# Will this change to a Trainium2 kernel pass its check?

The kernel runs 3 model parts in a row (ditl, santa, persimmon) on the 8 cores of one Trainium2 chip. It is written with Tile and Bass and kept as a source tree under src/, which a build step joins into one file. The check builds it, runs it in the instruction-level simulator with the race detector on, and compares the outputs with a reference. The source before the change passes.

## The change

~~~diff
--- a/src/common/env.py
+++ b/src/common/env.py
@@ -5,6 +5,7 @@
         self.tc, self.nc, self.ins, self.outs, self.arena = tc, tc.nc, ins, outs, arena
         self.sems = [[tc.alloc_semaphore(f"{e}{i}") for e in ENGINES] for i in range(2)]
         self.stream = self.consts = self.pid = None
+        self.later = []
         self.y0_all = self.nc.dram_tensor("y0_all", [8, 128, 1024], BF16)
         self.y1 = [self.nc.dram_tensor(f"y1_{g}", [4, 8, 48, 512], BF16) for g in range(2)]
 
--- a/src/common/exchange.py
+++ b/src/common/exchange.py
@@ -22,7 +22,7 @@
         to = peers[rank]
         cc.remote_dma(dst[rank], src, remote_sem=cc.sems[slot], pid=to.peer_pid, routing_id=to.peer_routing_id, dma_engine_mask=to.peer_dma_mask)
         if rank == 0 and sends:
-            cc.wait_inc(cc.sems[slot], sends * sum(p.peer_dma_mask.bit_count() for p in peers), acquire=[whole])
+            cc.wait_inc(cc.sems[slot], sends * sum(p.peer_dma_mask.bit_count() for p in peers), acquire=whole if isinstance(whole, list) else [whole])
 def from_core_7(env, cc, slot, dst, src):
     for arm in env.tc.SwitchCoreId([mybir.EngineType.Pool], n=128):
         rank = arm.logical % CORES
--- a/src/santa/ffn.py
+++ b/src/santa/ffn.py
@@ -24,12 +24,12 @@
         env.stream.go(nc.tensor)
         s.free(s.pe, h2s, *ws)
         s.free(s.act, getattr(m, f"hid{g}{part}"), m.cols)
-def down(env, m, g, nb, between=None):
+def down(env, m, g, nb, i, between=None):
     nc, a, hids = env.nc, env.arena, [getattr(m, f"hid{g}{i}") for i in range(4)]
     part = getattr(m, f"part{g}{nb % (4, 3)[g]}")
     ws = [env.stream.get(f"b_down{j}") for j in range(4)]
-    with section(env, f"b_down{g}{nb}", nb % 2) as s:
-        groups = Groups(env, s, (6, 7) if nb % 2 == 0 else (7, 6))
+    with section(env, f"b_down{g}{nb}", i % 2) as s:
+        groups = Groups(env, s, (6, 7) if i % 2 == 0 else (7, 6))
         for t in range(3):
             def matmuls(bank):
                 for k in range(cfg.HID):
@@ -43,23 +43,27 @@
         s.free(s.pe, *hids, *ws)
         s.free(s.act, part)
     return part
-def add_up(env, m, g, nb, which, b, stats=None):
-    nc, a, fold, rows = env.nc, env.arena, env.consts.fold, slice(64 * (nb // 2), 64 * (nb // 2) + 48)
-    z, ps, cols = getattr(m, f"z{nb}"), env.arena.bank(b), slice(nb % 2 * 512, nb % 2 * 512 + 512)
-    y, x1 = (m.ya, m.yb)[nb % 2], (m.x10, m.x11)[g]
-    with section(env, f"b_sum{g}{nb}", which) as s:
+def add_up(env, m, g, nbs, which, b, stats=None, go=False):
+    nc, a, pair = env.nc, env.arena, nbs[0] % 2
+    fold, ps, cols = env.consts.fold[:].rearrange("p t f -> p (t f)"), a.bank(b), slice(512 * pair, 512 * pair + 512)
+    zs, y, x1 = [getattr(m, f"z{nb}") for nb in nbs], (m.ya, m.yb)[pair], (m.x10, m.x11)[g]
+    rows = slice(0, 128) if len(nbs) == 2 else slice(64 * (nbs[0] // 2), 64 * (nbs[0] // 2) + 64)
+    with section(env, f"b_sum{g}{nbs[0]}", which) as s:
         for t in range(3):
-            last = nc.tensor.matmul(ps[rows], fold[:, t, :], z[:, t, :], start=t == 0, stop=t == 2)
-        if g == 0 and nb == 3:
+            f = fold[:, 48 * t : min(48 * t + 64, 144)]
+            for nb, z in zip(nbs, zs):
+                at = 64 * (nb // 2)
+                last = nc.tensor.matmul(ps[at : at + f.shape[1]], f, z[:, t, :], start=t == 0 and nb == nbs[0], stop=t == 2, skip_group_check=True)
+        if go:
             env.stream.go(nc.tensor)
         nc.vector.wait_ge(s.pe.sem, s.pe.up(last))
         n = s.dve.up(nc.vector.tensor_tensor(out=y[rows], in0=ps[rows], in1=x1[rows, cols], op=ADD))
         s.free(s.dve, *a.banks(b))
         if stats is not None:
             nc.vector.wait_ge(s.dve.sem, n)
-            s.dve.up(nc.vector.bn_stats(out=stats[rows, 6 * (nb % 2) : 6 * (nb % 2) + 6], in_=y[rows]))
+            s.dve.up(nc.vector.bn_stats(out=stats[rows, 6 * pair : 6 * pair + 6], in_=y[rows]))
             s.free(s.dve, stats)
-        s.free(s.pe, z, fold)
+        s.free(s.pe, *zs, env.consts.fold)
         s.free(s.dve, y, x1)
-    return y[rows]
+    return [y[64 * (nb // 2) : 64 * (nb // 2) + 48] for nb in nbs]
 
--- a/src/santa/layer.py
+++ b/src/santa/layer.py
@@ -83,78 +83,74 @@
         ffn.up(env, m, 1, 3, env.b_up)
         env.stream.pause()
         out.add_bias(env, m, 0, 4)
-def down(env, cc, slot, g, nb, between=None, then=None):
+def down(env, cc, slot, g, nb, i, between=None, then=None):
     m = env.santa
-    part = ffn.down(env, m, g, nb, between)
+    part = ffn.down(env, m, g, nb, i, between)
     if then:
         then(env)
     exchange.scatter(cc, slot, getattr(m, f"z{nb}")[:], part[:], "R (S i) t f -> S (R i) t f", i=16)
     env.stream.sent(part)
-def add_up(env, cc, slot, g, nb, which, b=None, later=None, sends=1):
-    m, dst, whole = env.santa, env.y1[g][nb], env.y1[g][nb - sends + 1 : nb + 1] if sends > 1 else env.y1[g][nb]
-    y = ffn.add_up(env, m, g, nb, which, 4 + nb % 2 if b is None else b, env.persimmon.work if g else None)
-    send = lambda: exchange.to_core_0(env, cc, slot, [dst[r] for r in range(8)], y, whole, sends)
-    send() if later is None else later.append(send)
+def add_up(env, cc, slot, g, nbs, which, b, later=None, go=False):
+    for i, (nb, y) in enumerate(zip(nbs, ffn.add_up(env, env.santa, g, nbs, which, b, env.persimmon.work if g else None, go))):
+        n = len(nbs) if i == len(nbs) - 1 else 0
+        send = lambda cc, nb=nb, y=y, n=n: exchange.to_core_0(env, cc, slot, [env.y1[g][nb][r] for r in range(8)], y, [env.y1[g][k] for k in nbs], n)
+        send(cc) if later is None else later.append(send)
 def store(env, g, nb):
     cols = slice(nb * 512, (nb + 1) * 512)
     with exchange.on_core_0(env):
         env.nc.sync.dma_start(out=env.outs[1][384 * g : 384 * g + 384, cols].rearrange("(r i) f -> r i f", i=48), in_=env.y1[g][nb])
 def block_1(env):
     tc, m, stream = env.tc, env.santa, env.stream
-    landing = [m.z0[:], m.z1[:], m.z2[:], m.z3[:], env.y1[1][0:2]]
-    with tc.collective(replica_groups=ALL, shared_outs=landing, sems=6) as cc:
-        for nb in range(4):
-            down(env, cc, nb, 1, nb)
-            ditl.store(env, nb)
-            if nb:
-                persimmon.load_projection(env, nb - 1)
-            if nb > 1:
-                add_up(env, cc, 2 + nb, 1, nb - 2, nb % 2)
-def block_0(env):
-    tc, m, c, stream, later = env.tc, env.santa, env.persimmon, env.stream, []
-    with tc.collective(replica_groups=ALL, shared_outs=[c.hs[:], c.xr[:], env.y1[1][2:4], m.z0[:]], sems=5) as cc:
+    with tc.collective(replica_groups=ALL, shared_outs=[m.z0[:], m.z1[:], m.z2[:], m.z3[:]], sems=4) as cc:
+        for i, nb in enumerate(out.ORDER):
+            down(env, cc, i, 1, nb, i)
+            ditl.store(env, i)
+            if i:
+                persimmon.load_projection(env, i - 1)
         ffn.up(env, m, 0, 0, env.b_up)
         stream.pause()
         ditl.store(env, 4)
+        add_up(env, None, 1, 1, (0, 2), 1, 6, env.later)
+        add_up(env, None, 2, 1, (1, 3), 0, 7, env.later)
+def block_0(env):
+    tc, m, c, stream = env.tc, env.santa, env.persimmon, env.stream
+    with tc.collective(replica_groups=ALL, shared_outs=[c.hs[:], c.xr[:], env.y1[1][:, :, :, :], m.z0[:]], sems=5) as cc:
+        ffn.up(env, m, 0, 1, env.b_up, persimmon.level(env))
+        for send in env.later:
+            send(cc)
+        stream.pause()
         ditl.store(env, 5)
-        add_up(env, cc, 1, 1, 2, 1, 6, later)
-        ffn.up(env, m, 0, 1, env.b_up)
+        persimmon.load_values(env, (0,))
+        persimmon.norm(env)
+        persimmon.share(env, cc, 0, 4)
+        ffn.up(env, m, 0, 2, env.b_up)
         stream.pause()
-        persimmon.load_values(env, (0,))
         store(env, 1, 0)
-        add_up(env, cc, 2, 1, 3, 0, 7, later)
-        ffn.up(env, m, 0, 2, env.b_up, persimmon.level(env))
-        for send in later:
-            send()
+        store(env, 1, 2)
+        ffn.up(env, m, 0, 3, env.b_up)
         stream.pause()
         store(env, 1, 1)
-        persimmon.norm(env)
-        persimmon.share(env, cc, 0, 4)
-        ffn.up(env, m, 0, 3, env.b_up)
-        stream.pause()
-        store(env, 1, 2)
-        down(env, cc, 3, 0, 0, persimmon.project(env), persimmon.rotate)
+        down(env, cc, 3, 0, 0, 0, persimmon.project(env), persimmon.rotate)
         store(env, 1, 3)
         persimmon.load_values(env, (1, 2))
     landing = [m.z1[:], m.z2[:], m.z3[:], c.mixes[:], c.ys[:], env.y1[0][:, :, :, :]]
     with tc.collective(replica_groups=ALL, shared_outs=landing, sems=8) as cc:
-        down(env, cc, 0, 0, 1, persimmon.score(env))
+        down(env, cc, 0, 0, 2, 1, persimmon.score(env))
         persimmon.load_output(env)
         persimmon.maxima(env)
-        down(env, cc, 1, 0, 2, persimmon.exponents(env))
-        add_up(env, cc, 4, 0, 0, 1, sends=0)
-        down(env, cc, 2, 0, 3, persimmon.weigh(env))
+        down(env, cc, 1, 0, 1, 2, persimmon.exponents(env))
+        down(env, cc, 2, 0, 3, 3, persimmon.weigh(env))
         persimmon.weigh_rest(env)
         persimmon.mix(env, cc, 3)
-        add_up(env, cc, 4, 0, 1, 0, sends=2)
-        add_up(env, cc, 5, 0, 2, 1)
-        add_up(env, cc, 6, 0, 3, 0)
+        add_up(env, cc, 4, 0, (0, 2), 0, 4)
+        add_up(env, cc, 5, 0, (1,), 1, 5)
+        add_up(env, cc, 6, 0, (3,), 0, 4, go=True)
         warm.up(env, 5, 3, 1)
         persimmon.output(env, cc, 7)
         store(env, 0, 0)
+        store(env, 0, 2)
         stream.pause()
         store(env, 0, 1)
-        store(env, 0, 2)
         store(env, 0, 3)
         stream.close()
         persimmon.finish(env)
~~~

## Review

The change reorders the down projections of blocks 1 and 0 and merges add_up sums into pairs. Which files make up src/, and which of them hold the exchange and arena code that the change leans on?

~~~text
$ wc -l src/*
     1 src/NAME
   206 src/build.py
    28 src/common/arena.py
     6 src/common/bias.py
    15 src/common/columns.py
    58 src/common/consts.py
     9 src/common/env.py
    36 src/common/exchange.py
    18 src/common/groups.py
    55 src/common/norm.py
    26 src/common/section.py
    40 src/common/stream.py
    13 src/common/tokens.py
    15 src/common/types.py
    17 src/common/warm.py
     5 src/common/weights.py
    85 src/ditl/attention.py
     6 src/ditl/config.py
    54 src/ditl/ffn.py
    80 src/ditl/layer.py
    35 src/ditl/ln.py
    64 src/ditl/mod.py
    35 src/ditl/out.py
    72 src/ditl/pipeline.py
    48 src/ditl/plan.py
    94 src/ditl/qkv.py
    17 src/ditl/weights.py
    24 src/main.py
     5 src/persimmon/config.py
    22 src/persimmon/keys.py
    61 src/persimmon/layer.py
    27 src/persimmon/ln.py
    15 src/persimmon/out.py
    41 src/persimmon/plan.py
    25 src/persimmon/prepare.py
    21 src/persimmon/proj.py
    50 src/persimmon/rotate.py
    18 src/persimmon/scores.py
    28 src/persimmon/softmax.py
    54 src/persimmon/values.py
    13 src/persimmon/weights.py
    85 src/santa/attention.py
     5 src/santa/config.py
    64 src/santa/ffn.py
    39 src/santa/fold.py
   160 src/santa/layer.py
    55 src/santa/ln.py
    75 src/santa/out.py
    52 src/santa/plan.py
    58 src/santa/qkv.py
    13 src/santa/weights.py
    10 src/schedule.py
  2158 total
~~~

block_1 calls down for nb 0 to 3 in order before the change and out.ORDER after it. Does ffn.down use weights that depend on nb, and how does add_up write its bank before the change?

~~~text
$ cat -n src/santa/ffn.py | sed -n '1,64p'
1	from src.common.groups import Groups
2	from src.common.section import section
3	from src.common.types import ACT, ADD
4	from src.santa import config as cfg
5	def gelu(env, m, s, g, n, bank, bias):
6	    out = getattr(m, f"hid{g}{n // 2}")[:, n % 2, :].rearrange("p (t s i) -> p s t i", t=3, s=8)
7	    return env.nc.scalar.activation(out, bank[:, 0:384].rearrange("p (s t i) -> p s t i", s=8, t=3), ACT.Gelu_apprx_tanh, bias=m.cols[:, bias + n : bias + n + 1])
8	def up(env, m, g, part, bias, between=None):
9	    nc, a, h2s = env.nc, env.arena, (m.h2s0, m.h2s1)[g]
10	    ws = [env.stream.get(f"b_up{j}") for j in range(4)]
11	    with section(env, f"b_up{g}{part}", part % 2) as s:
12	        groups = Groups(env, s, (4, 5))
13	        for n in (2 * part, 2 * part + 1):
14	            def matmuls(bank):
15	                for k in range(cfg.KT):
16	                    last = nc.tensor.matmul(bank[:, 0:384], ws[k // 4][:, k % 4, n * 128 : (n + 1) * 128], h2s[:, :, k, :], start=k == 0, stop=k == cfg.KT - 1)
17	                return last
18	            groups.run(matmuls, (nc.scalar, s.act, lambda bank: [gelu(env, m, s, g, n, bank, bias)]))
19	            s.free(s.act, a.psum[4 + n % 2])
20	            if between and n % 2 == 0:
21	                between(s)
22	        if g == 0 and part == 3:
23	            nc.scalar.preload_act_table(ACT.Exp)
24	        env.stream.go(nc.tensor)
25	        s.free(s.pe, h2s, *ws)
26	        s.free(s.act, getattr(m, f"hid{g}{part}"), m.cols)
27	def down(env, m, g, nb, between=None):
28	    nc, a, hids = env.nc, env.arena, [getattr(m, f"hid{g}{i}") for i in range(4)]
29	    part = getattr(m, f"part{g}{nb % (4, 3)[g]}")
30	    ws = [env.stream.get(f"b_down{j}") for j in range(4)]
31	    with section(env, f"b_down{g}{nb}", nb % 2) as s:
32	        groups = Groups(env, s, (6, 7) if nb % 2 == 0 else (7, 6))
33	        for t in range(3):
34	            def matmuls(bank):
35	                for k in range(cfg.HID):
36	                    last = nc.tensor.matmul(bank, hids[k // 2][:, k % 2, t * 128 : (t + 1) * 128], ws[k // 2][:, k % 2, nb * 512 : (nb + 1) * 512], start=k == 0, stop=k == cfg.HID - 1)
37	                return last
38	            groups.run(matmuls, (nc.scalar, s.act, lambda bank: [nc.scalar.copy(part[:, t, :], bank)]))
39	            if between:
40	                between(s, t)
41	            s.free(s.act, a.psum[groups.banks[t % 2]])
42	        env.stream.go(nc.tensor)
43	        s.free(s.pe, *hids, *ws)
44	        s.free(s.act, part)
45	    return part
46	def add_up(env, m, g, nb, which, b, stats=None):
47	    nc, a, fold, rows = env.nc, env.arena, env.consts.fold, slice(64 * (nb // 2), 64 * (nb // 2) + 48)
48	    z, ps, cols = getattr(m, f"z{nb}"), env.arena.bank(b), slice(nb % 2 * 512, nb % 2 * 512 + 512)
49	    y, x1 = (m.ya, m.yb)[nb % 2], (m.x10, m.x11)[g]
50	    with section(env, f"b_sum{g}{nb}", which) as s:
51	        for t in range(3):
52	            last = nc.tensor.matmul(ps[rows], fold[:, t, :], z[:, t, :], start=t == 0, stop=t == 2)
53	        if g == 0 and nb == 3:
54	            env.stream.go(nc.tensor)
55	        nc.vector.wait_ge(s.pe.sem, s.pe.up(last))
56	        n = s.dve.up(nc.vector.tensor_tensor(out=y[rows], in0=ps[rows], in1=x1[rows, cols], op=ADD))
57	        s.free(s.dve, *a.banks(b))
58	        if stats is not None:
59	            nc.vector.wait_ge(s.dve.sem, n)
60	            s.dve.up(nc.vector.bn_stats(out=stats[rows, 6 * (nb % 2) : 6 * (nb % 2) + 6], in_=y[rows]))
61	            s.free(s.dve, stats)
62	        s.free(s.pe, z, fold)
63	        s.free(s.dve, y, x1)
64	    return y[rows]
~~~

What is out.ORDER, and does src/santa/out.py pair two sums in one bank in the way the changed add_up does?

~~~text
$ cat -n src/santa/out.py | sed -n '1,75p'
1	from src.common import bias
2	from src.common.section import section
3	from src.common.types import ADD
4	ORDER = (0, 2, 1, 3)
5	def load(env, m):
6	    halves = [env.ins[name][h : h + 1024] for name in ("santa_b_o", "santa_b_down") for h in (0, 1024)]
7	    bias.load(env.nc.sync, m.brow, halves)
8	def build(env, m):
9	    nc, c = env.nc, env.consts
10	    for lo in (0, 64):
11	        rows = slice(lo, lo + 64)
12	        wide = lambda t: t[rows, rows].unsqueeze(1).broadcast_to([64, 2, 64])
13	        nc.vector.tensor_scalar_mul(m.pairs32[rows].rearrange("p (b f) -> p b f", b=2), wide(c.ident32), 0.5)
14	        nc.vector.tensor_copy(m.pairs16[rows].rearrange("p (b f) -> p b f", b=2), wide(c.ident))
15	class Products:
16	    def __init__(self, env, m, g, banks):
17	        self.env, self.m, self.g, self.banks, self.at, self.busy = env, m, g, banks, 0, {}
18	    def run(self, s, n, dve=True):
19	        nc, m, g, w, mix = self.env.nc, self.m, self.g, self.env.stream.get("b_o"), (self.m.mix0, self.m.mix1)[self.g]
20	        for _ in range(n):
21	            nb, j, b = ORDER[self.at // 3], self.at % 3, self.banks[self.at % len(self.banks)]
22	            count, value, before = self.busy.get(b, (None, 0, None))
23	            if before is s:
24	                nc.tensor.wait_ge(count.sem, value)
25	            bank, part = self.env.arena.bank(b), getattr(m, f"po{g}{nb}")
26	            for h in range(2):
27	                last = nc.tensor.matmul(bank, mix[:, h, 128 * j : 128 * j + 128], w[:, h, 512 * nb : 512 * nb + 512], start=h == 0, stop=h == 1)
28	            eng, count, copy = ((nc.scalar, s.act, nc.scalar.copy), (nc.vector, s.dve, nc.vector.tensor_copy))[self.at % 2 and dve]
29	            eng.wait_ge(s.pe.sem, s.pe.up(last))
30	            self.busy[b] = (count, count.up(copy(part[:, j, :], bank)), s)
31	            s.free(count, part, self.env.arena.psum[b])
32	            self.at += 1
33	        s.free(s.pe, mix, w)
34	def products(env, p, n, which):
35	    with section(env, "b_out", which) as s:
36	        p.run(s, n)
37	def add(env, m, s, g, pair, x):
38	    nc, c, b = env.nc, env.consts, 4 + 2 * (1 - g) + pair
39	    ps, own, cols = env.arena.bank(b), slice(64 * g, 64 * g + 64), slice(512 * pair, 512 * pair + 512)
40	    nc.tensor.matmul(ps, m.pairs16[own], x[own, cols], start=True, stop=False, skip_group_check=True)
41	    halves = [(h, slice(64 * h, 64 * h + 48)) for h in range(2)]
42	    for h, rows in halves:
43	        nc.tensor.matmul(ps[rows], c.ones[32 * h : 32 * h + 1, 0:48], m.brow[32 * h : 32 * h + 1, cols], start=False, stop=False, skip_group_check=True)
44	    zs = [getattr(m, f"zo{g}{pair + 2 * h}") for h in range(2)]
45	    for t in range(3):
46	        for h, rows in halves:
47	            last = nc.tensor.matmul(ps[rows], c.fold[:, t, :], zs[h][:, t, :], start=False, stop=t == 2, skip_group_check=True)
48	    nc.vector.wait_ge(s.pe.sem, s.pe.up(last))
49	    n = s.dve.up(nc.vector.bn_stats(out=work(m, g)[:, 6 * pair : 6 * pair + 6], in_=ps))
50	    nc.scalar.wait_ge(s.dve.sem, n)
51	    x1 = (m.x10, m.x11)[g]
52	    s.act.up(nc.scalar.copy(x1[:, cols], ps))
53	    s.free(s.pe, m.pairs16, x, m.brow, c.ones, c.fold, *zs)
54	    s.free(s.dve, m.work)
55	    s.free(s.act, x1, *env.arena.banks(b))
56	def work(m, g):
57	    return m.work[:, 32 * g : 32 * g + 32]
58	def sums(env, m, g, pair, x, which):
59	    with section(env, "b_x1", which) as s:
60	        add(env, m, s, g, pair, x)
61	def add_bias(env, m, g, first, hold_pool=False):
62	    nc, a, c, x1 = env.nc, env.arena, env.consts, (m.x10, m.x11)[g]
63	    with section(env, "b_bd", 0) as s:
64	        for pair in range(2):
65	            b, cols = first + pair, slice(512 * pair, 512 * pair + 512)
66	            for h in range(2):
67	                p = slice(64 + 32 * h, 65 + 32 * h)
68	                last = nc.tensor.matmul(a.bank(b)[64 * h : 64 * h + 64], c.ones[p, 0:64], m.brow[p, cols], start=True, stop=True)
69	            nc.vector.wait_ge(s.pe.sem, s.pe.up(last))
70	            s.dve.up(nc.vector.tensor_tensor(out=x1[:, cols], in0=a.bank(b), in1=x1[:, cols], op=ADD))
71	            s.free(s.dve, *a.banks(b))
72	        if hold_pool:
73	            nc.gpsimd.wait_ge(s.pe.sem, s.pe.n)
74	        s.free(s.pe, m.brow, c.ones)
75	        s.free(s.dve, x1)
~~~

The change passes a list of landing parts as acquire to wait_inc and sends up to 16 messages on a slot. How do to_core_0 and scatter increment and wait in src/common/exchange.py?

~~~text
$ cat -n src/common/exchange.py | sed -n '1,36p'
1	from contextlib import contextmanager
2	from concourse import mybir
3	from concourse.replica_groups import get_cc_xor_peer_info
4	from src.common.types import CORES
5	class Due:
6	    total = {}
7	def _land(cc, slot, inc, wait, acquire, sources=()):
8	    key = (id(cc), slot)
9	    Due.total[key] = Due.total.get(key, 0) + inc
10	    if wait:
11	        cc.wait_inc(cc.sems[slot], Due.total.pop(key), acquire=acquire if isinstance(acquire, list) else [acquire], acquire_for_writing=list(sources))
12	def gather(cc, slot, dst, src, pattern, wait=True, acquire=None):
13	    inc = cc.remote_dma_broadcast_einops(dst, src, remote_sem=cc.sems[slot], repeat=pattern)
14	    _land(cc, slot, inc, wait, dst if acquire is None else acquire)
15	def scatter(cc, slot, dst, src, pattern, wait=True, acquire=None, **sizes):
16	    inc = cc.remote_dma_broadcast_einops(dst, src, remote_sem=cc.sems[slot], rearrange=pattern, sizes=sizes or None)
17	    _land(cc, slot, inc, wait, dst if acquire is None else acquire)
18	def to_core_0(env, cc, slot, dst, src, whole, sends=1):
19	    for arm in env.tc.SwitchCoreId([mybir.EngineType.Pool], n=128):
20	        rank = arm.logical % CORES
21	        peers = [get_cc_xor_peer_info(arm.logical - rank + r, r, node_id_4=arm.node_id_4) for r in range(CORES)]
22	        to = peers[rank]
23	        cc.remote_dma(dst[rank], src, remote_sem=cc.sems[slot], pid=to.peer_pid, routing_id=to.peer_routing_id, dma_engine_mask=to.peer_dma_mask)
24	        if rank == 0 and sends:
25	            cc.wait_inc(cc.sems[slot], sends * sum(p.peer_dma_mask.bit_count() for p in peers), acquire=[whole])
26	def from_core_7(env, cc, slot, dst, src):
27	    for arm in env.tc.SwitchCoreId([mybir.EngineType.Pool], n=128):
28	        rank = arm.logical % CORES
29	        peers = [get_cc_xor_peer_info(arm.logical - rank + 7, 7 ^ r, node_id_4=arm.node_id_4) for r in range(CORES)]
30	        for r, to in enumerate(peers if rank == 7 else ()):
31	            cc.remote_dma(dst, src(r), remote_sem=cc.sems[slot], pid=to.peer_pid, routing_id=to.peer_routing_id, dma_engine_mask=to.peer_dma_mask)
32	        cc.wait_inc(cc.sems[slot], peers[rank].peer_dma_mask.bit_count(), acquire=[dst])
33	@contextmanager
34	def on_core_0(env):
35	    with env.tc.If(env.pid == 0):
36	        yield
~~~

The changed add_up slices a.bank and frees a.banks. How does src/common/arena.py place tables and banks?

~~~text
$ cat -n src/common/arena.py | sed -n '1,28p'
1	from src.common.types import F32, KB, P
2	SLAB = 207 * KB
3	BANK = 512
4	class Arena:
5	    def __init__(self, nc, stack):
6	        self.nc = nc
7	        self.base = -(-nc.sbuf_base // 32) * 32
8	        self.slab = stack.enter_context(nc.sbuf_tensor("slab", [P, SLAB // 4], F32))
9	        assert nc.sbuf_base == self.base + SLAB
10	        pairs = [nc.alloc_psum_tensor(f"pair{i}", [P, 2, BANK], F32) for i in range(2)]
11	        self.psum = [pairs[0], pairs[0], pairs[1], pairs[1], *(nc.alloc_psum_tensor(f"bank{i}", [P, 1, BANK], F32) for i in range(4, 8))]
12	    def place(self, name, shape, dtype, at):
13	        size = 4 if dtype == F32 else 2
14	        for d in shape[1:]:
15	            size *= d
16	        assert at % 32 == 0 and at + size <= SLAB, (name, at, size)
17	        return self.nc.alloc_sbuf_tensor_at(name, list(shape), dtype, offset=self.base + at)
18	    def table(self, layer, rows):
19	        out = Table()
20	        for name, (shape, dtype, at) in rows.items():
21	            setattr(out, name, self.place(f"{layer}_{name}", shape, dtype, at))
22	        return out
23	    def bank(self, i, n=1):
24	        return self.psum[i][:, :, :] if n == 2 else self.psum[i][:, i % 2 if i < 4 else 0, :]
25	    def banks(self, *which):
26	        return list({id(self.psum[i]): self.psum[i] for i in which}.values())
27	class Table:
28	    pass
~~~

Hazards from the lines read: ffn.down and ORDER agree by nb, so weights stay whole; the second half of each paired bank gets no start at t 0 and may keep old sums (wrong values); slots 1 and 2 may miscount; Pool may block at block_0 entry. What does docs/ say that start does to a bank's other rows?

~~~text
$ grep -rnE 'start=|start flag|zero region|accumulat|skip_group_check|pending' docs
(library or docs, not printed)
~~~

The changed add_up flattens fold and slices it in steps of 48 columns with a width of at most 64. What shape does src/common/consts.py give fold, and what are its values?

~~~text
$ cat -n src/common/consts.py | sed -n '1,58p'
1	from concourse import mybir
2	from src.common.types import ADD, AX, BF16, F32, KB, P, POW
3	TABLE = {
4	    **{f"power{i}": ([P, 2], F32, 207 * KB - 256 + 32 * i) for i in range(5)},
5	    "ident": ([P, P], BF16, 0),
6	    "ones": ([P, P], BF16, 256),
7	    "blocks": ([P, 4, P], BF16, 512),
8	    "causal": ([P, P], BF16, 1536),
9	    "causal_t": ([P, P], BF16, 1792),
10	    "ident32": ([P, P], F32, 2048),
11	    "ones32": ([P, P], F32, 2560),
12	    "minus_half": ([P, 1], F32, 3072),
13	    "sixteen": ([P, 16], F32, 3104),
14	    "fold": ([P, 3, 48], BF16, 3168),
15	    "eight": ([P, 8], F32, 3456),
16	    "first8": ([P, 8], BF16, 3488),
17	    "stack": ([P, 64], BF16, 3520),
18	    "pairs": ([48, 24], F32, 3648),
19	    "unused": ([P, 1], F32, 3776),
20	    "parity": ([48, 2], F32, 3744),
21	}
22	NEG = -(2.0**100)
23	def build(env):
24	    nc, c = env.nc, env.arena.table("const", TABLE)
25	    env.consts = c
26	    pick, eq = nc.gpsimd.affine_select, mybir.AluOpType.is_equal
27	    nc.gpsimd.memset(c.ones32[:], 1.0)
28	    pick(out=c.ident32[:], in_=c.ones32[:], pattern=[[-1, P]], compare_op=eq, fill=0.0, base=0, channel_multiplier=1)
29	    nc.gpsimd.memset(c.ones[:], 1.0)
30	    pick(out=c.ident[:], in_=c.ones[:], pattern=[[-1, P]], compare_op=eq, fill=0.0, base=0, channel_multiplier=1)
31	    nc.gpsimd.memset(c.minus_half[:], -0.5)
32	    return c
33	def build_rest(env):
34	    nc, c = env.nc, env.consts
35	    pick, eq, ge = nc.gpsimd.affine_select, mybir.AluOpType.is_equal, mybir.AluOpType.is_ge
36	    for b in range(4):
37	        for lo in (0, 64):
38	            pick(out=c.blocks[lo : lo + 64, b, :], in_=c.ones[lo : lo + 64, :], pattern=[[0, P]], compare_op=eq, fill=0.0, base=-b, channel_multiplier=1)
39	    for mask, step in ((c.causal, 1), (c.causal_t, -1)):
40	        nc.gpsimd.memset(mask[:], 0.0)
41	        pick(out=mask[:], in_=mask[:], pattern=[[step, P]], compare_op=ge, fill=NEG, base=0, channel_multiplier=-step)
42	    nc.gpsimd.memset(c.fold[:], 0.0)
43	    ready_pool(env)
44	def ready_pool(env, rows=slice(0, P)):
45	    c = env.consts
46	    env.nc.gpsimd.tensor_tensor(out=c.unused[rows], in0=c.ones32[rows, 0:1], in1=c.minus_half[rows], op=POW)
47	def build_sums(env):
48	    nc, c = env.nc, env.consts
49	    add = lambda out, in_: nc.vector.tensor_reduce(out=out, in_=in_, axis=AX, op=ADD)
50	    add(c.sixteen[:], c.ident32[:].rearrange("p (r i) -> p i r", i=16))
51	    for t in range(3):
52	        nc.vector.tensor_copy(c.fold[:, t, 16 * t : 16 * t + 16], c.sixteen[:])
53	    add(c.eight[:], c.ident32[:].rearrange("p (r i) -> p r i", i=16))
54	    nc.vector.tensor_copy(c.first8[:], c.ident[:, 0:128:16])
55	    for lo in (0, 64):
56	        nc.vector.tensor_copy(c.stack[lo : lo + 64, :], c.ident[lo : lo + 64, lo : lo + 64])
57	    add(c.pairs[:], c.ident32[0:48, 0:48].rearrange("p (g b) -> p g b", b=2))
58	    add(c.parity[:], c.ident32[0:48, 0:48].rearrange("p (g b) -> p b g", b=2))
~~~

For TRN2, docs/trainium-docs/engines/06-advanced-details.md line 154 and memories/02-psum.md lines 13 and 14 say that start clears the written bits, not the data, of the whole bank that holds the output, in each quadrant of 32 partitions that its matmul writes. consts.py gives fold 3 by 48 columns. What more does 02-psum.md say of quadrants not written?

~~~text
$ grep -rnE 'quadrant|zero region|stale|has_written' docs/trainium-docs/memories/02-psum.md
(library or docs, not printed)
~~~

The down sections hand their matmuls to Groups with banks 6 and 7, whose order now follows i. How does src/common/groups.py cycle banks and wait before a bank is used again?

~~~text
$ cat -n src/common/groups.py | sed -n '1,18p'
1	class Groups:
2	    def __init__(self, env, s, banks):
3	        self.env, self.s, self.banks, self.at = env, s, banks, 0
4	        self.freed = {b: None for b in banks}
5	    def run(self, matmuls, *outs):
6	        b = self.banks[self.at % len(self.banks)]
7	        self.at += 1
8	        for count, n in self.freed[b] or ():
9	            self.env.nc.tensor.wait_ge(count.sem, n)
10	        bank = self.env.arena.bank(b)
11	        n = self.s.pe.up(matmuls(bank))
12	        self.freed[b] = []
13	        for engine, count, f in outs:
14	            engine.wait_ge(self.s.pe.sem, n)
15	            for inst in f(bank):
16	                count.up(inst)
17	            self.freed[b].append((count, count.n))
18	        return bank
~~~

groups.py reuses a bank after its reader's wait within one section, and does not clear it. 02-psum.md lines 14, 127 and 166 confirm that start clears the bank's written bits only in the quadrants its matmul writes, and line 169 names a group check. What does the simulator do, with skip_group_check set, for an add onto data of an earlier group?

~~~text
$ cat -n docs/trainium-docs/memories/02-psum.md | sed -n '126,172p'
(library or docs, not printed)
~~~

By 02-psum.md lines 161, 166 and 168 to 170, with the group check off, a start False matmul in the simulator sums with the old data under a set bit and replaces it under a clear one; it raises if the sum would land on bytes last written through another tensor, or if the bit is still unknown and the data is not zero. Are arena.py line 10 and 11 the whole list of PSUM tensors, so that banks 4, 6 and 7 each have one owner?

~~~text
$ grep -rnE 'alloc_psum_tensor|psum_tensor\(|memset\(|skip_group_check' src
src/ditl/layer.py:27:    nc.vector.memset(m.v[:], 1.0)
src/ditl/attention.py:33:                                    start=j == 0 and i == 0, stop=j == 7, skip_group_check=True)
src/ditl/qkv.py:11:        nc.vector.memset(m.q[lo : lo + 64, h], 0.0)
src/ditl/qkv.py:12:        nc.vector.memset(m.k[lo : lo + 64, h], 1.0)
src/ditl/qkv.py:13:    nc.vector.memset(m.mw[:], 0.0)
src/ditl/qkv.py:63:        nc.tensor.matmul(ps.rearrange("p (j f) -> p j f", j=4), c.ones[0:1, :], m.vrow[:].unsqueeze(1).broadcast_to([1, 4, 128]), start=True, stop=False, skip_group_check=True)
src/ditl/qkv.py:67:                    last = nc.tensor.matmul(ps[64 * r : 64 * r + 64, 128 * j : 128 * j + 128], self.xs[:, 2 * j + r, k, :], m.wf[:, V, k, :], start=False, stop=k == 7, skip_group_check=True)
src/common/arena.py:10:        pairs = [nc.alloc_psum_tensor(f"pair{i}", [P, 2, BANK], F32) for i in range(2)]
src/common/arena.py:11:        self.psum = [pairs[0], pairs[0], pairs[1], pairs[1], *(nc.alloc_psum_tensor(f"bank{i}", [P, 1, BANK], F32) for i in range(4, 8))]
src/common/consts.py:27:    nc.gpsimd.memset(c.ones32[:], 1.0)
src/common/consts.py:29:    nc.gpsimd.memset(c.ones[:], 1.0)
src/common/consts.py:31:    nc.gpsimd.memset(c.minus_half[:], -0.5)
src/common/consts.py:40:        nc.gpsimd.memset(mask[:], 0.0)
src/common/consts.py:42:    nc.gpsimd.memset(c.fold[:], 0.0)
src/santa/out.py:40:    nc.tensor.matmul(ps, m.pairs16[own], x[own, cols], start=True, stop=False, skip_group_check=True)
src/santa/out.py:43:        nc.tensor.matmul(ps[rows], c.ones[32 * h : 32 * h + 1, 0:48], m.brow[32 * h : 32 * h + 1, cols], start=False, stop=False, skip_group_check=True)
src/santa/out.py:47:            last = nc.tensor.matmul(ps[rows], c.fold[:, t, :], zs[h][:, t, :], start=False, stop=t == 2, skip_group_check=True)
src/persimmon/layer.py:9:        env.nc.gpsimd.memset(t[:], 1.0)
src/persimmon/values.py:11:    last = nc.tensor.matmul(ps[:, 192:384].rearrange("p (g n) -> p g n", n=8), c.ones[:], m.px[:, :, 8, :], start=False, stop=True, skip_group_check=True)
src/persimmon/prepare.py:17:    nc.gpsimd.memset(m.qm[:], 0.0)
src/persimmon/softmax.py:9:        s.dve.up(nc.vector.memset(near[:, 24:32], 0.0))
~~~

The last result shows arena.py lines 10 and 11 as the whole list of PSUM tensors, and no memset of a bank in src/. What result does the check give for the paired sums whose second half has no start?

## Verdict

1. In block 1 the change sums nb 0 and 2 in bank 6, and 1 and 3 in bank 7; in block 0 it pairs just 0 and 2, in bank 4. In a pair, start is True just at t == 0 for nbs[0], rows 0 to 63.
2. Before, every add_up had start=t == 0 for its own rows (ffn.py line 52), and out.add opens all 128 rows (out.py line 40).
3. 02-psum.md lines 14, 127 and 166: start clears bits just in the quadrants written, so rows 64 to 127 keep theirs. Bank 6 and 7 hold full 128-row, 512-column products of down (ffn.py line 36), bits set; Groups clears nothing and src/ has no memset of a bank. The sums for nb 2 and 3 of block 1, and nb 2 of block 0 on bank 4 after ffn.up (in the 384 columns that up writes), therefore add onto old finite values.
4. skip_group_check silences the group check (line 169); the raise of line 168 needs a bit still unknown, that of line 170 a different tensor, and arena.py lines 10 and 11 give each of these banks one tensor. No error, no NaN.
5. Slots 1 and 2 each take two sends and one wait for both.
6. In the slices of fold for t 0 and 1, the 16 columns past 48 are zero.
7. Open: build order of the late sends on Pool, z release at block_0 entry, and the tolerance; a cycle is unlikely since sends precede share as before. The stale sums weigh most.

Forecast: wrong values.

## The check

~~~text
tile_stack_ditl_santa_persimmon.py: 50 modules, 2004 lines
Relative error of output 0 in the simulator: 2.409e-03
Relative error of output 1 in the simulator: 2.286e-01
Relative error of output 2 in the simulator: 1.207e-01
E   AssertionError: relative error 2.285925e-01 > 2e-2 in output 1
E   assert 0.22859253026281515 < 0.02
1 failed
~~~

## Finding the cause

The check gave wrong values: output 0 at 2.409e-03, output 1 at 2.286e-01 against a limit of 2e-2, output 2 at 1.207e-01, with no exception from the race detector. Does a start at t 0 on both halves of the paired bank bring outputs 1 and 2 under the limit?

The message names output 1, and output 0 is sound. In the changed add_up of src/santa/ffn.py the matmul has start=t == 0 and nb == nbs[0], so the second nb of a pair never opens its group in rows 64 to 127. On TRN2, start clears the bank's written bits just in the quadrants of 32 partitions that its matmul writes, here rows 0 to 63. Rows 64 to 127 of banks 6 and 7 hold the last full products of down, with bits set, and bank 4 those of up, in 384 columns. The sums for nb 2 and 3 of block 1 and nb 2 of block 0 add onto them. Block 1 then likely passes the error to output 2 through level and xr.

~~~diff
--- a/src/santa/ffn.py
+++ b/src/santa/ffn.py
@@ -53,7 +53,7 @@
             f = fold[:, 48 * t : min(48 * t + 64, 144)]
             for nb, z in zip(nbs, zs):
                 at = 64 * (nb // 2)
-                last = nc.tensor.matmul(ps[at : at + f.shape[1]], f, z[:, t, :], start=t == 0 and nb == nbs[0], stop=t == 2, skip_group_check=True)
+                last = nc.tensor.matmul(ps[at : at + f.shape[1]], f, z[:, t, :], start=t == 0, stop=t == 2, skip_group_check=True)
         if go:
             env.stream.go(nc.tensor)
         nc.vector.wait_ge(s.pe.sem, s.pe.up(last))
~~~

With a start at t 0 on both halves, each half clears its own two quadrants and neither touches the other's. Output 1 and output 2 likely fall to a few parts in a thousand, output 0 should stay at 2.409e-03, and the check should pass.

~~~text
tile_stack_ditl_santa_persimmon.py: 50 modules, 2004 lines
Relative error of output 0 in the simulator: 2.409e-03
Relative error of output 1 in the simulator: 4.862e-03
Relative error of output 2 in the simulator: 5.115e-03
1 passed
~~~

## Why

In the changed add_up of src/santa/ffn.py, the two sums of a pair share one PSUM bank, but in a pair start was true just for the first sum at t == 0, which writes rows 0 to 63. By memories/02-psum.md, on TRN2 a start clears the written bits, not the data, of the whole 2 KiB bank holding its output, in each quadrant of 32 partitions that its matmul writes. Rows 64 to 127 thus kept their bits, and the second sum likely added onto earlier products. Restoring start=t == 0 alone took output 1 from 2.286e-01 to 4.862e-03 and output 2 from 1.207e-01 to 5.115e-03. The runs do not isolate the banks' shares or the path to output 2.

Here the check passed where every add_up sum opened with a start over its own rows, and failed where the second of each pair had none.

Read before the verdict: src/santa/ffn.py:1-64, src/santa/out.py:1-75, src/common/exchange.py:1-36, src/common/arena.py:1-28, src/common/consts.py:1-58, src/common/groups.py:1-18, docs/trainium-docs/memories/02-psum.md:126-172.
